# Will this change to a Trainium2 kernel pass its check?

The kernel runs 3 model parts in a row (internvit, dcn, santa) on the 8 cores of one Trainium2 chip. It is written with Tile and Bass and kept as a source tree under src/, which a build step joins into one file. The check builds it, runs it in the instruction-level simulator with the race detector on, and compares the outputs with a reference. The source before the change passes.

## The change

~~~diff
--- a/src/common/norm.py
+++ b/src/common/norm.py
@@ -6,6 +6,17 @@
     for i in range(n):
         ins = k.nc.vector.bn_stats(st[:, i, :], x[:, i * width : (i + 1) * width])
     return f.dve.tick(ins)
+def to_rows(k, f, bank, st, out, ready):
+    n = st.shape[0]
+    f.pe.wait(ready)
+    m = f.pe.tick(k.nc.tensor.transpose(bank[0:12, 0:n], st, k.c.identf[0:n, 0:n]))
+    f.act.wait(m)
+    return f.act.tick(k.nc.scalar.copy(out, bank[0:12, 0:n])), m
+def from_rows(k, f, bank, rows):
+    n = rows.shape[2]
+    for r in range(8):
+        ins = k.nc.tensor.transpose(bank[0:n, 12 * r : 12 * r + 12], rows[:, r, :], k.c.identf[0:12, 0:12])
+    return bank[0:n, 0:96].rearrange("p (r b c) -> p r b c", r=8, b=2), f.pe.tick(ins)
 def aggregate(k, f, mv, parts):
     for out, part in zip(mv, parts, strict=True):
         ins = k.nc.vector.bn_aggr(out, part)
--- a/src/dcn/cross0.py
+++ b/src/dcn/cross0.py
@@ -68,8 +68,7 @@
         z0, z1 = c.cross(const), c.deep(const)
         f.finish(z0, k.stream.slot("c0"))
         f.finish(z1, k.stream.slot("d1"), d.yT)
-        for t, a in ((d.hsA, 96), (d.hsBC, 160), (d.ysT, 192)):
-            f.finish(f.pool.tick(k.nc.gpsimd.memset(t[:, a : a + 12], 0.0)), t)
+        f.finish(f.pool.tick(k.nc.gpsimd.memset(d.hsBC[:, 160:172], 0.0)), d.hsBC)
         f.finish(c.crossed, pp[2], d.bc0, d.pk2, d.cols2)
         f.finish(c.hidden, pp[2], d.cols2)
         for m in out[2:]:
--- a/src/dcn/cross1.py
+++ b/src/dcn/cross1.py
@@ -3,7 +3,7 @@
 from src.dcn.rows import turn_own
 from src.internvit.feed import down
 from src.internvit.mlp import share_b
-from src.common.norm import statistics
+from src.common.norm import statistics, to_rows
 from src.common.pe import accumulate, turn
 from src.common.types import ACT, ALU, LOG_EXP, P
 class Second:
@@ -46,7 +46,7 @@
     def statistics(self):
         k, f, p = self.k, self.f, self.p
         self.taken = statistics(k, f, p.st[0 : p.rows], self.turned, p.blocks, self.rows)
-        f.finish(self.taken, p.hs_tile)
+        f.finish(self.taken, p.st_tile)
     def keep(self):
         k, f, p = self.k, self.f, self.p
         f.act.wait(self.rows, self.taken)
@@ -60,9 +60,14 @@
         a.product()
         a.evacuate()
         down(k, f, m, pp[3], None, range(6, 8))
-        for step in (a.total, a.hidden, a.turn, a.statistics, a.keep):
+        for step in (a.total, a.hidden, a.turn, a.statistics):
             step()
         out, _ = share(k, f, d.parts[1], pp[1:3])
+        f.pe.wait(a.summed)
+        rows, turned = to_rows(k, f, pp[0][:, 1, :], d.stA[0:96, :], d.stTA[0:12, :], a.taken)
+        f.finish(rows, d.stTA, pp[0])
+        f.finish(turned, d.stA)
+        a.keep()
         done = down(k, f, m, pp[3], None, range(8, 12))
         out, shared = share(k, f, d.parts[2], pp[1:3], *out)
         f.finish(done, m.hid, pp[3], k.stream.slot("down1"), k.stream.slot("down2"))
@@ -82,10 +87,9 @@
         turned = turn_own(k, f, m.y0A, m.y0rA, s.every0["A"], pp[1][:, 1, :])
         c.within(f).product()
         c.evacuate()
-        b.within(f).product(*shared)
-        c.turn()
         f.finish(c.crossed, pp[0])
         f.finish(turned, pp[1])
-        f.finish(c.rows, pp[3])
+        for mark in shared:
+            f.finish(mark, pp[3])
     return b, c
 
--- a/src/dcn/finish.py
+++ b/src/dcn/finish.py
@@ -1,10 +1,11 @@
-from src.common.norm import aggregate, inverse_root
+from src.common.norm import aggregate, from_rows, inverse_root, to_rows
 from src.common.pe import accumulate, blocks, turn
 from src.common.types import ALU, BF16, LOG_EXP, P
-def normalize(k, f, d, p):
+def normalize(k, f, d, p, stall, *ready):
     nc, r = k.nc, slice(0, p.rows)
     xp, mv, rs = p.xp[r], p.mv[r], p.rs[r]
-    m = aggregate(k, f, [mv[:, b, :] for b in range(p.blocks)], [p.stall[r, :, b, :] for b in range(p.blocks)])
+    f.dve.wait(*ready)
+    m = aggregate(k, f, [mv[:, b, :] for b in range(p.blocks)], [stall[r, :, b, :] for b in range(p.blocks)])
     root = inverse_root(k, f, rs, mv[:, :, 1], k.c.eps5[r], m)
     f.dve.wait(m)
     for b in range(p.blocks):
@@ -22,7 +23,7 @@
     m = f.dve.tick(k.nc.vector.tensor_copy(every[0 : p.rows, 0], p.y1[0 : p.rows]))
     f.finish(m, every, p.y1)
 def rows(k, f, d, p, banks, every):
-    ready = normalize(k, f, d, p)
+    ready = normalize(k, f, d, p, p.stall)
     for b in range(p.blocks):
         m, z = deep(k, f, d, p, b, banks[b], ready)
     f.finish(m, p.xp, p.hsall_tile, p.mv, p.rs, d.gn, p.y1)
@@ -33,20 +34,22 @@
     nc, pp, p = k.nc, k.arena.pp, d.parts[0]
     with k.flows.section("dcn_tokens") as f:
         bank = [pp[0][:, i, 0:P].bitcast(BF16).rearrange("p (m q) -> p m q", m=2) for i in range(2)]
-        y1T = d.ysT[:].bitcast(BF16)[:, 0:384].rearrange("p (m t) -> p m t", m=2)
-        st3 = d.ysT[:, 192:204].rearrange("p (b c) -> p b c", b=2)
-        ready = normalize(k, f, d, p)
+        stall, s1 = from_rows(k, f, pp[2][:, 0, :], d.stTallA[0:12])
+        ready = normalize(k, f, d, p, stall, s1)
+        f.finish(s1, d.stTallA, k.c.identf)
         made = [deep(k, f, d, p, b, pp[1][:, b, :], ready) for b in range(2)]
         for b, (m, z) in enumerate(made):
             f.pe.wait(m)
             t = f.pe.tick(turn(k, [bank[b][:, i, 0:96] for i in range(2)], blocks(p.y1[0:96, b, :], 2)))
             f.dve.wait(m)
-            sm = f.dve.tick(nc.vector.bn_stats(st3[0:96, b, :], p.y1[0:96, b, :]))
+            sm = f.dve.tick(nc.vector.bn_stats(d.st3[0:96, 6 * b : 6 * b + 6], p.y1[0:96, b, :]))
             f.act.wait(t)
-            ym = f.act.tick(nc.scalar.copy(y1T[:, :, p.block(b)], bank[b][:, :, 0:96]))
-        f.finish(sm, d.ysT)
-        f.finish(ym, d.ysT, pp[0])
-        f.finish(m, pp[1], p.xp, p.hsall_tile, p.mv, p.rs, d.gn, k.c.eps5)
+            ym = f.act.tick(nc.scalar.copy(d.y1T[:, :, p.block(b)], bank[b][:, :, 0:96]))
+        s3, turned = to_rows(k, f, pp[2][:, 1, :], d.st3[0:96, :], d.st3T[0:12, :], sm)
+        f.finish(s3, d.st3T, pp[2])
+        f.finish(turned, d.st3)
+        f.finish(ym, d.y1T, pp[0])
+        f.finish(m, pp[1], p.xp, p.mv, p.rs, d.gn, k.c.eps5)
         f.finish(sm, p.y1)
         f.finish(t, p.y1, k.c.ident)
         f.finish(z, p.hsall_tile, d.bn, d.bd3, k.stream.slot("d23"))
--- a/src/dcn/parts.py
+++ b/src/dcn/parts.py
@@ -10,13 +10,19 @@
         n, tiles = self.n, "A" if name == "A" else "BC"
         total, at, st = (n, 0, 0) if name == "A" else (SHARED[0], 192 * (name == "C"), 12 * (name == "C"))
         cols = slice(at, at + n)
-        for t in ("x1h", "x1all", "d2p", "d2got", "hs", "hsall"):
+        for t in ("x1h", "x1all", "d2p", "d2got"):
             setattr(self, t + "_tile", getattr(d, t + tiles))
         self.yT = d.yT[:, :, :, column : column + per]
         x = slice(2 * at, 2 * at + 2 * n)
         self.x1h = self.x1h_tile[:, x].rearrange("p (m q) -> p m q", m=2)
         self.x1all = self.x1all_tile[:, :, x].rearrange("p r (m q) -> p r m q", m=2)
         self.d2p, self.d2got = self.d2p_tile[:, :, cols], self.d2got_tile[:, :, cols]
+        if name == "A":
+            self.hs_tile, self.hsall_tile, self.st_tile = d.h2A, d.h2allA, d.stA
+            self.h2, self.h2all, self.st = d.h2A, d.h2allA, d.stA[:].rearrange("p (b c) -> p b c", b=2)
+            return
+        self.hs_tile = self.st_tile = d.hsBC
+        self.hsall_tile = d.hsallBC
         st = slice(total // 2 + st, total // 2 + st + 6 * blocks)
         self.st = self.hs_tile[:, st].rearrange("p (b c) -> p b c", b=blocks)
         self.stall = self.hsall_tile[:, :, st].rearrange("p r (b c) -> p r b c", b=blocks)
--- a/src/dcn/plan.py
+++ b/src/dcn/plan.py
@@ -12,7 +12,11 @@
     "gn": ([256], BF16, 69632),
     "bn": ([256], BF16, 70144),
     "bd3": ([256], BF16, 70656),
-    "ysT": ([204], F32, 71168),
+    "y1T": ([2, 192], BF16, 71168),
+    "stA": ([12], F32, 71936),
+    "st3": ([12], F32, 72000),
+    "stTA": ([96], F32, 58880),
+    "st3T": ([96], F32, 65024),
     "pk2": ([128], BF16, 72192),
     "cols2": ([47], F32, 72448),
     **parts("mv", lambda n, b: [b, 2], F32, 77504, 77536, 77632),
@@ -23,12 +27,13 @@
 }
 OVER_UP = {
     "x1allBC": ([8, 640], BF16, 0),
-    "hsallA": ([8, 108], F32, 10240),
+    "h2allA": ([8, 192], BF16, 10240),
     "hsallBC": ([8, 178], F32, 13696),
     "d2gotBC": ([8, 320], BF16, 19392),
     "d2pA": ([8, 192], BF16, 24512),
     "d2pBC": ([8, 320], BF16, 27584),
 }
+OVER_WO = {"stTallA": ([8, 96], F32, 0), "st3all": ([8, 96], F32, 3072)}
 OVER_C0 = {
     **parts("x2", lambda n, b: [2, 8 * n], F32, 0, 1536, 3072),
     "xpA": ([2, 256], F32, 4096),
@@ -36,7 +41,7 @@
 }
 LATER = {
     **parts("y1", lambda n, b: [b, 256], BF16, 40960, 41984, 43008),
-    "hsA": ([108], F32, 43520),
+    "h2A": ([192], BF16, 43520),
     "hsBC": ([178], F32, 43968),
     "xpC": ([1, 256], F32, 63488),
 }
--- a/src/santa/mlp.py
+++ b/src/santa/mlp.py
@@ -3,21 +3,25 @@
 from src.common.pe import turn
 from src.common.types import BF16, P
 from src.santa.down import down
-from src.santa.up import Norm, spread, token_block, up
-def run_up(k, s, b, c):
+from src.santa.up import Norm, spread, statistics, up
+def run_up(k, d, s, b, c):
     pp, nc = k.arena.pp, k.nc
     with k.flows.section("santa_up") as f:
         for p in (b, c):
             p.within(f)
-        norm = Norm(k, f, s, spread(k, f, s, pp[2], b.evacuate), pp[2])
+        ready = statistics(k, f, s, pp[2][:, 1, 256:512], d.st3all)
+        b.product()
+        c.turn()
+        b.evacuate()
+        norm = Norm(k, f, s, spread(k, f, s, pp[2], *ready), pp[2])
         banks = [pp[i // 2][:, i % 2, :].rearrange("p (m q) -> p m q", m=2) for i in range(4)]
         between = {2: [b.turn], 3: [c.statistics, b.statistics], 5: [c.keep, b.keep]}
         between[10] = [lambda: b.total(b.kept), lambda: c.total(c.kept), b.hidden, c.hidden]
         hid, done = up(k, f, s, norm, banks, between)
-        tokens = s.ys[:].bitcast(BF16).rearrange("p r c -> p (r c)")
+        blocks = s.yall[:].rearrange("p r m t -> p (r m) t")
         for i in range(2):
-            m = f.dve.tick(nc.vector.tensor_copy(s.res[:, i, :], tokens[:, bass.ds(k.pid // 2 * 408 + k.pid % 2 * 192 + 1632 * i, 192)]))
-        f.finish(m, s.res, s.ys)
+            m = f.dve.tick(nc.vector.tensor_copy(s.res[:, i : i + 1, :], blocks[:, bass.ds(k.pid + 8 * i, 1), :]))
+        f.finish(m, s.res, s.yall)
         f.finish(norm.last, pp[2], s.mv)
         f.finish(norm.h[15], s.tt, s.rs, k.c.eps5)
         f.finish(hid, pp[0], pp[1], s.hid, k.tail.cols)
@@ -40,11 +44,11 @@
         for n in range(4):
             b, g = n // 2, n % 2
             bank = pp[n // 2][:, n % 2, :].bitcast(BF16)[0:96, :]
-            blocks = [token_block(s, j)[:, 96 * b : 96 * b + 96] for j in range(8 * g, 8 * g + 8)]
+            blocks = [s.yall[:, j // 2, j % 2, 96 * b : 96 * b + 96] for j in range(8 * g, 8 * g + 8)]
             t = f.pe.tick(turn(k, [bank[:, P * i : P * i + P] for i in range(8)], blocks))
             lane, copy = ((f.dve, nc.vector.tensor_copy), (f.act, nc.scalar.copy))[n % 2]
             lane.wait(t)
             m = lane.tick(copy(s.every1["A"][0:96, b, 1024 * g : 1024 * g + 1024], bank))
             f.finish(m, s.every1["A"], pp[0], pp[1])
-        f.finish(t, s.ys, k.c.ident)
+        f.finish(t, s.yall, k.c.ident)
 
--- a/src/santa/plan.py
+++ b/src/santa/plan.py
@@ -8,7 +8,7 @@
     "y2b1": ([128], BF16, 58112),
     "bd": ([256], BF16, 72640),
     "hid": ([8, 192], BF16, 77824),
-    "ys": ([8, 204], F32, 81408),
+    "yall": ([8, 2, 192], BF16, 81920),
 }
 OVER_Y = {"every0A": ([8, 512], BF16, 0)}
 OVER_UP = {
--- a/src/santa/up.py
+++ b/src/santa/up.py
@@ -1,15 +1,17 @@
 from src.santa import config as cfg
-from src.common.norm import aggregate, inverse_root
-from src.common.types import ACT, ALU, BF16, GELU, P
-def token_block(s, j):
-    return s.ys[:].bitcast(BF16)[:, j // 2, 192 * (j % 2) : 192 * (j % 2) + 192]
-def spread(k, f, s, bank, beside):
+from src.common.norm import aggregate, from_rows, inverse_root
+from src.common.types import ACT, ALU, GELU, P
+def statistics(k, f, s, bank, rows):
+    stall, m = from_rows(k, f, bank, rows[0:12])
+    f.finish(m, rows)
+    f.dve.wait(m)
+    m = aggregate(k, f, [s.mv[0:96, b, :] for b in range(2)], [stall[:, :, b, :] for b in range(2)])
+    r = inverse_root(k, f, s.rs[0:96], s.mv[0:96, :, 1], k.c.eps5[0:96], m)
+    k.nc.scalar.preload_act_table_set(GELU)
+    return m, r
+def spread(k, f, s, bank, *ready):
     nc, c = k.nc, k.c
-    m = aggregate(k, f, [s.mv[0:96, b, :] for b in range(2)], [s.ys[0:96, :, 192 + 6 * b : 198 + 6 * b] for b in range(2)])
-    r = inverse_root(k, f, s.rs[0:96], s.mv[0:96, :, 1], c.eps5[0:96], m)
-    nc.scalar.preload_act_table_set(GELU)
-    beside()
-    f.pe.wait(m, r)
+    f.pe.wait(*ready)
     for i in range(2):
         for b in range(2):
             col = s.mv[0:96, b, 0:1] if i == 0 else s.rs[0:96, b : b + 1]
@@ -22,7 +24,7 @@
         k, f, s, nc, n = self.k, self.f, self.s, self.k.nc, len(self.h)
         t = s.tt[:, n % 4, :]
         f.dve.wait(self.spread, self.h[n - 4] if n > 3 else None)
-        m = f.dve.tick(nc.vector.tensor_tensor(t, token_block(s, j), self.rows[:, 0, 0:192], ALU.subtract))
+        m = f.dve.tick(nc.vector.tensor_tensor(t, s.yall[:, j // 2, j % 2, :], self.rows[:, 0, 0:192], ALU.subtract))
         f.dve.wait(m)
         m = self.last = f.dve.tick(nc.vector.tensor_tensor(t, t, self.rows[:, 1, 0:192], ALU.mult))
         f.act.wait(m)
--- a/src/schedule.py
+++ b/src/schedule.py
@@ -10,7 +10,7 @@
 from src.santa import mlp as smlp
 from src.santa.down import reduce
 from src.setup import arrivals, setup
-SEMS = 25
+SEMS = 27
 def run(k):
     v, m, d, s = setup(k)
     pp, tiles = k.arena.pp, arrivals(v, m, d, s)
@@ -40,14 +40,15 @@
     vmlp.total_a(k, m)
     line.gather((d.yT, m.y0A, "R p j q -> S p R j q"))
 def dcn(k, line, m, d, s):
-    gather = lambda n, p: line.gather((getattr(d, n + "all" + p), getattr(d, n + ("h" if n == "x1" else "") + p), "R p c -> S p R c"))
+    gather = lambda out, mine: line.gather((out, mine, "R p c -> S p R c"))
     swap = lambda p: line.swap((getattr(d, "d2got" + p), getattr(d, "d2p" + p), "R p s c -> s p R c"))
     cross0.run(k, d, m)
-    gather("x1", "A"), swap("A")
+    gather(d.x1allA, d.x1hA), swap("A")
     cross1.run_a(k, d, m)
-    gather("hs", "A"), gather("x1", "BC")
+    gather(d.stTallA[0:12], d.stTA[0:12]), gather(d.h2allA, d.h2A), gather(d.x1allBC, d.x1hBC)
     finish.run_a(k, d, s)
-    line.gather((s.ys, d.ysT, "R p c -> S p R c"))
+    gather(d.st3all[0:12], d.st3T[0:12])
+    line.gather((s.yall, d.y1T, "R p m t -> S p R m t"))
     tokens_sent = line.keep_count()
     swap("BC")
     others = cross1.others(k, d, m, s)
@@ -57,8 +58,8 @@
         k.stream.behind_sends(f, "sd3")
     vmlp.total_b(k, m)
     line.to_first(own_rows(s, m, "A"))
-    smlp.run_up(k, s, *others)
-    gather("hs", "BC")
+    smlp.run_up(k, d, s, *others)
+    gather(d.hsallBC, d.hsBC)
 def small_loads(k, f, d, s):
     b_down = k.ins[santa.N + "b_down"]
     weights.load_columns(k, f, d)
--- a/src/setup.py
+++ b/src/setup.py
@@ -14,7 +14,7 @@
     k.stream.plan(vit.loads(ins) + dcn.loads(ins) + santa.loads(ins), SLOTS)
     place, over = k.arena.place, k.arena.over_slots
     v, m, d, s = place("vit", vplan.ENTER), place("mlp", vplan.MLP), place("dcn", dplan.PLACES), place("santa", splan.PLACES)
-    more = [(d, place("dcn2", dplan.LATER)), (d, over("dcn3", dplan.OVER_UP, 2, 4)), (d, over("dcn4", dplan.OVER_C0, 10))]
+    more = [(d, place("dcn2", dplan.LATER)), (d, over("dcn3", dplan.OVER_UP, 2, 4)), (d, over("dcn4", dplan.OVER_C0, 10)), (d, over("dcn5", dplan.OVER_WO, 1))]
     more += [(s, place("santa2", splan.OVER_Y)), (s, over("santa3", splan.OVER_UP, 2, 4))]
     more += [(s, over(f"santa_{n}", places, n)) for n, places in splan.OVER_SLOTS.items()]
     for layer, tensors in more:
@@ -29,6 +29,6 @@
     k.tail = Pack(k, dcn.COLUMNS + santa.COLUMNS, d.pk2, d.cols2)
     return v, m, d, s
 def arrivals(v, m, d, s):
-    parts = [d.yT, *(getattr(d, n + p) for n in ("x1all", "d2got", "hsall") for p in ("A", "BC"))]
-    return [v.srall, v.gotA, v.gotB, m.hA1, m.hB, m.gA, m.gB, *parts, s.ys, *s.every0.values(), *s.every1.values(), s.got0, s.got1, *s.every2a, *s.every2b]
+    parts = [d.yT, *(getattr(d, n + p) for n in ("x1all", "d2got") for p in ("A", "BC")), d.h2allA, d.hsallBC, d.stTallA, d.st3all]
+    return [v.srall, v.gotA, v.gotB, m.hA1, m.hB, m.gA, m.gB, *parts, s.yall, *s.every0.values(), *s.every1.values(), s.got0, s.got1, *s.every2a, *s.every2b]
 
~~~

## Review

The diff places new tiles in src/dcn/plan.py: stTA at 58880, st3T at 65024, y1T, stA and st3 from 71168 on, h2A at 43520, and in OVER_WO stTallA and st3all, which the setup.py hunk puts over slot 1. Which other tiles of this plan lie on those bytes, and under which group is each placed?

~~~text
$ cat -n src/dcn/plan.py | sed -n '1,60p'
1	from src.common.types import BF16, F32
2	PER = {"A": 24, "B": 24, "C": 16}
3	def parts(name, shape, dtype, *at):
4	    return {name + p: (shape(per, per // 16 + per // 24), dtype, a) for (p, per), a in zip(PER.items(), at, strict=True)}
5	PLACES = {
6	    "yT": ([8, 8, 64], BF16, 0),
7	    **parts("own", lambda n, b: [2, 8 * n], BF16, 55296, 56064, 56832),
8	    **parts("x1", lambda n, b: [2, 8 * n], F32, 57344, 63488, 62464),
9	    "x1hA": ([384], BF16, 65536),
10	    "x1hBC": ([640], BF16, 66304),
11	    **parts("h1", lambda n, b: [2, 8 * n], BF16, 67584, 68352, 69120),
12	    "gn": ([256], BF16, 69632),
13	    "bn": ([256], BF16, 70144),
14	    "bd3": ([256], BF16, 70656),
15	    "ysT": ([204], F32, 71168),
16	    "pk2": ([128], BF16, 72192),
17	    "cols2": ([47], F32, 72448),
18	    **parts("mv", lambda n, b: [b, 2], F32, 77504, 77536, 77632),
19	    **parts("rs", lambda n, b: [b], F32, 77568, 77600, 77792),
20	    "bc0": ([2], F32, 77728),
21	    "d2gotA": ([8, 192], BF16, 77824),
22	    "x1allA": ([8, 384], BF16, 81920),
23	}
24	OVER_UP = {
25	    "x1allBC": ([8, 640], BF16, 0),
26	    "hsallA": ([8, 108], F32, 10240),
27	    "hsallBC": ([8, 178], F32, 13696),
28	    "d2gotBC": ([8, 320], BF16, 19392),
29	    "d2pA": ([8, 192], BF16, 24512),
30	    "d2pBC": ([8, 320], BF16, 27584),
31	}
32	OVER_C0 = {
33	    **parts("x2", lambda n, b: [2, 8 * n], F32, 0, 1536, 3072),
34	    "xpA": ([2, 256], F32, 4096),
35	    "xpB": ([2, 256], F32, 6144),
36	}
37	LATER = {
38	    **parts("y1", lambda n, b: [b, 256], BF16, 40960, 41984, 43008),
39	    "hsA": ([108], F32, 43520),
40	    "hsBC": ([178], F32, 43968),
41	    "xpC": ([1, 256], F32, 63488),
42	}
~~~

The read shows x1A ending at 57344 plus 1536 = 58880, x1B at 63488 plus 1536 = 65024, where stTA and st3T begin; x1hA begins at 65536. Other plans were not shown. The diff's setup hunk uses place and over_slots; which plans and slots use those bytes, and who defines them?

~~~text
$ grep -rnE '\], (F32|BF16|U8|I32|FP8)[A-Z0-9]*, [0-9]+|def (place|over|over_slots|finish|gather|swap|launch|section|keep_count|within|plan|load|slot|turn_own|share|down|share_b)\(|SLOT|SEMS|_AT =|BASE' src
src/internvit/norm2.py:44:    def finish(self):
src/internvit/feed.py:23:def down(k, f, m, pair, hid, blocks=range(16)):
src/internvit/mlp.py:66:def share_b(k, f, m, pair, done):
src/internvit/plan.py:3:    "xnT": ([8, 1024], BF16, 0),
src/internvit/plan.py:4:    **{f"xs{i}": ([2, 1024], BF16, 16384 + 4096 * i) for i in range(4)},
src/internvit/plan.py:5:    "raw": ([4, 512], F32, 16384),
src/internvit/plan.py:6:    "rsb": ([2, 512], F32, 32768),
src/internvit/plan.py:7:    "xl": ([1024], BF16, 36864),
src/internvit/plan.py:8:    "pT": ([4, 512], BF16, 81920),
src/internvit/plan.py:9:    "rc": ([512], F32, 86016),
src/internvit/plan.py:10:    "wraw": ([3, 8, 128], BF16, 38912),
src/internvit/plan.py:11:    "ws": ([3, 8, 128], BF16, 45056),
src/internvit/plan.py:12:    "qa": ([2, 1024], BF16, 51200),
src/internvit/plan.py:13:    "ka": ([2, 1024], BF16, 55296),
src/internvit/plan.py:14:    "va": ([2, 8, 128], BF16, 59392),
src/internvit/plan.py:15:    "srall": ([8, 128], BF16, 63488),
src/internvit/plan.py:16:    "mixa": ([512], BF16, 63488),
src/internvit/plan.py:17:    "mixb": ([512], BF16, 64512),
src/internvit/plan.py:18:    "gotA": ([8, 64], BF16, 65536),
src/internvit/plan.py:19:    "gotB": ([8, 64], BF16, 66560),
src/internvit/plan.py:20:    "xo": ([1024], BF16, 67584),
src/internvit/plan.py:21:    "xb": ([8, 128], F32, 69632),
src/internvit/plan.py:22:    "lift": ([384], BF16, 69632),
src/internvit/plan.py:23:    "head": ([384], BF16, 70400),
src/internvit/plan.py:24:    "tail": ([384], F32, 71168),
src/internvit/plan.py:25:    "sr": ([128], BF16, 72704),
src/internvit/plan.py:26:    "bsel": ([8, 9], BF16, 72960),
src/internvit/plan.py:27:    "rscol": ([8], F32, 73120),
src/internvit/plan.py:28:    "lnv": ([1], F32, 73152),
src/internvit/plan.py:29:    "t9": ([3, 3], BF16, 73184),
src/internvit/plan.py:30:    "pk1": ([128], BF16, 73984),
src/internvit/plan.py:31:    "gain": ([8], F32, 74496),
src/internvit/plan.py:32:    "gb": ([2, 8], BF16, 74592),
src/internvit/plan.py:33:    "cols1": ([64], F32, 74656),
src/internvit/plan.py:34:    "cols1b": ([64], BF16, 74912),
src/internvit/plan.py:35:    "brow": ([3, 128], BF16, 75168),
src/internvit/plan.py:36:    "st6": ([2, 6], F32, 76000),
src/internvit/plan.py:37:    "mr": ([3], F32, 76064),
src/internvit/plan.py:38:    "mneg": ([2, 4, 72], BF16, 76512),
src/internvit/plan.py:39:    "beat": ([1], F32, 76128),
(158 lines in all)
~~~

The list stopped at 40 lines inside src/internvit/plan.py, so it showed ENTER tiles on those bytes but neither over_slots nor slot 1. From place, over_slots, gather, keep_count and finish in the diff: which files define them, and where are SEMS and SLOTS set?

~~~text
$ grep -rnE 'def (place|over|over_slots|finish|gather|swap|to_first|section|keep_count|wait|tick|slot|behind_sends|run_a|others|__init__)\(|SLOTS( =|\b.*import)|SEMS|OVER_WO|place_all|preload_act|identf' src
src/internvit/norm2.py:6:    def __init__(self, k, f, v, m, name, stats, helper):
src/internvit/norm2.py:44:    def finish(self):
src/internvit/feed.py:5:    def __init__(self, k, f, m, half):
src/internvit/mlp.py:10:        nc.scalar.preload_act_table_set(GELU)
src/internvit/mlp.py:24:        nc.scalar.preload_act_table_set(LOG_EXP)
src/internvit/mlp.py:33:        nc.scalar.preload_act_table_set(GELU)
src/internvit/attend.py:7:    def __init__(self, k, v, maxbufs, scorebanks, mixbanks):
src/internvit/qkv.py:23:    def __init__(self, k, f, v):
src/internvit/ln1.py:14:    k.nc.scalar.preload_act_table_set(LOG_EXP)
src/internvit/ln1.py:93:    def __init__(self, k, f, v):
src/schedule.py:13:SEMS = 25
src/schedule.py:20:    with k.x.line(SEMS, [t[:] for t in tiles]) as line:
src/dcn/parts.py:6:    def __init__(self, d, name, per, blocks, column):
src/dcn/cross0.py:12:    def __init__(self, k, f, d, p, before=None):
src/dcn/finish.py:32:def run_a(k, d, s):
src/dcn/finish.py:56:        k.nc.scalar.preload_act_table_set(LOG_EXP)
src/dcn/cross1.py:10:    def __init__(self, k, d, p, product_bank, sum_bank, rows_bank):
src/dcn/cross1.py:45:        f.finish(self.rows, p.x2, k.c.identf)
src/dcn/cross1.py:55:def run_a(k, d, m):
src/dcn/cross1.py:58:        k.nc.scalar.preload_act_table_set(LOG_EXP)
src/dcn/cross1.py:74:def others(k, d, m, s):
src/common/params.py:3:    def __init__(self, k, names, raw, cols, colsb=None):
src/common/arena.py:14:    def __init__(self, nc, stack):
src/common/arena.py:23:    def over_slots(self, layer, places, slot, n=1):
src/common/arena.py:27:    def place(self, layer, places, area=WORK_AT, limit=WORK_BYTES):
src/common/flow.py:5:    def __init__(self, eng, sem, section):
src/common/flow.py:7:    def tick(self, ins):
src/common/flow.py:11:    def wait(self, *marks):
src/common/flow.py:17:    def __init__(self, done, lanes, section):
src/common/flow.py:25:    def finish(self, mark, *tensors):
src/common/flow.py:32:    def __init__(self, tc):
src/common/flow.py:39:    def section(self, name):
src/common/stream.py:2:    def __init__(self, tc, arena):
src/common/stream.py:11:    def slot(self, key):
src/common/stream.py:28:    def behind_sends(self, flow, upto):
src/common/consts.py:4:    "identf": ([P], F32, 0),
src/common/consts.py:20:        m = f.pool.tick(nc.gpsimd.memset(c.identf[:], 1.0))
src/common/consts.py:22:        m = f.pool.tick(nc.gpsimd.affine_select(out=c.identf[:], in_=c.identf[:], compare_op=ALU.is_equal, fill=0.0, base=0, pattern=[[-1, P]], channel_multiplier=1))
src/common/consts.py:24:        nc.vector.tensor_copy(c.ident[:], c.identf[:])
src/common/consts.py:32:        nc.vector.tensor_add(c.invs[:], c.identf[:, 6:7].broadcast_to([P, P]), c.identf[:, 7:8].broadcast_to([P, P]))
(59 lines in all)
~~~

The grep named src/common/arena.py lines 14 to 27 for placing, src/common/flow.py for waits and src/schedule.py line 13 for SEMS; the definition of gather was not shown. How does the arena place layers on slots, and which bytes is slot 1?

~~~text
$ cat -n src/common/arena.py | sed -n '1,60p'
1	from types import SimpleNamespace
2	from concourse import mybir
3	from src.common.types import BF16, F32, P
4	SLOTS, SLOT_BYTES = 15, 8192
5	CONST_BYTES = 1536
6	LATE_SLOTS, LATE_AT = 4, 8192
7	RING_AT = 0
8	CONST_AT = RING_AT + SLOTS * SLOT_BYTES
9	WORK_AT = CONST_AT + CONST_BYTES
10	WORK_BYTES = 86 * 1024
11	TOTAL = WORK_AT + WORK_BYTES
12	SIZE = {F32: 4, BF16: 2}
13	class Arena:
14	    def __init__(self, nc, stack):
15	        self.nc = nc
16	        base = -(-nc.sbuf_base // 32) * 32
17	        stack.enter_context(nc.sbuf_tensor("arena", [P, TOTAL + 32], mybir.dt.uint8))
18	        assert base + TOTAL <= nc.sbuf_usable_end
19	        self.base = base
20	        self.ring = [self._at(f"ring{i}", [SLOT_BYTES // 2], BF16, RING_AT + i * SLOT_BYTES) for i in range(SLOTS)]
21	        self.ring += [self._at(f"ring{SLOTS + i}", [SLOT_BYTES // 2], BF16, WORK_AT + LATE_AT + i * SLOT_BYTES) for i in range(LATE_SLOTS)]
22	        self.pp = [nc.alloc_psum_tensor(f"pp{i}", [P, 2, 512], F32) for i in range(4)]
23	    def over_slots(self, layer, places, slot, n=1):
24	        return self.place(layer, places, RING_AT + slot * SLOT_BYTES, n * SLOT_BYTES)
25	    def _at(self, name, free, dtype, offset):
26	        return self.nc.alloc_sbuf_tensor_at(name, [P, *free], dtype, offset=self.base + offset)
27	    def place(self, layer, places, area=WORK_AT, limit=WORK_BYTES):
28	        out = SimpleNamespace()
29	        for name, (free, dtype, offset) in places.items():
30	            size = SIZE[dtype]
31	            for n in free:
32	                size *= n
33	            assert offset % 32 == 0 and offset + size <= limit, (layer, name, offset, size)
34	            setattr(out, name, self._at(f"{layer}_{name}", free, dtype, area + offset))
35	        return out
~~~

From the same grep, src/common/flow.py holds tick, wait and finish. What does finish record for a tile, and what then orders the next owner of the same bytes?

~~~text
$ cat -n src/common/flow.py | sed -n '1,60p'
1	from contextlib import contextmanager
2	ENGINES = ("pe", "act", "dve", "pool", "sp")
3	SETS = 3
4	class Lane:
5	    def __init__(self, eng, sem, section):
6	        self.eng, self.sem, self.section, self.n, self.seen = eng, sem, section, 0, {}
7	    def tick(self, ins):
8	        ins.then_inc(self.sem, 1)
9	        self.n += 1
10	        return (self.sem, self.n, self.section)
11	    def wait(self, *marks):
12	        for mark in marks:
13	            if mark is not None and mark[2] == self.section and self.seen.get(id(mark[0]), 0) < mark[1]:
14	                self.seen[id(mark[0])] = mark[1]
15	                self.eng.wait_ge(mark[0], mark[1])
16	class Flow:
17	    def __init__(self, done, lanes, section):
18	        self.done, self.lanes, self.section, self.loads = done, lanes, section, {}
19	        for name, lane in lanes.items():
20	            setattr(self, name, lane)
21	    def load(self, lane, sem, out, in_):
22	        lane.eng.dma_start(out=out, in_=in_).then_inc(sem, 16)
23	        self.loads[sem] = self.loads.get(sem, 0) + 16
24	        return (sem, self.loads[sem], self.section)
25	    def finish(self, mark, *tensors):
26	        self.done.setdefault(mark[:2], []).extend(t[:] for t in tensors)
27	    def end(self, *tensors, lanes=ENGINES):
28	        for name in lanes:
29	            if self.lanes[name].n:
30	                self.finish((self.lanes[name].sem, self.lanes[name].n), *tensors)
31	class Flows:
32	    def __init__(self, tc):
33	        nc = tc.nc
34	        self.tc, self.count = tc, 0
35	        self.engines = dict(pe=nc.tensor, act=nc.scalar, dve=nc.vector, pool=nc.gpsimd, sp=nc.sync)
36	        shared = dict(pool=tc.alloc_semaphore("pool"), sp=None)
37	        self.sems = [shared | {e: tc.alloc_semaphore(f"{e}{i}") for e in ENGINES[:3]} for i in range(SETS)]
38	    @contextmanager
39	    def section(self, name):
40	        sems = self.sems[self.count % SETS]
41	        self.count += 1
42	        done = {}
43	        flow = Flow(done, {e: Lane(self.engines[e], sems[e], self.count) for e in ENGINES}, self.count)
44	        with self.tc.tile_critical(name=name, done=done):
45	            yield flow
46	            for lane in flow.lanes.values():
47	                if lane.n:
48	                    done.setdefault((lane.sem, lane.n), [])
49	            for sem, n in flow.loads.items():
50	                done.setdefault((sem, n), [])
~~~

arena.py lines 4, 7 and 23-24 put a slot n at 8192*n of the ring, and flow.py line 13 drops marks of another section. Hazards to settle: stTallA and st3all over slot 1, pp[3], now released in dcn_others on the shared marks, tiles at 58880 and 65024, SEMS. From setup.py in the diff: which loads are planned over the slots, and in what order?

~~~text
$ cat -n src/setup.py | sed -n '1,40p'
1	from types import SimpleNamespace
2	from src.common.params import Pack
3	from src.dcn import config as dcn
4	from src.dcn import plan as dplan
5	from src.dcn.parts import PARTS, Part
6	from src.internvit import config as vit
7	from src.internvit import plan as vplan
8	from src.santa import config as santa
9	from src.santa import plan as splan
10	SLOTS = [*range(19), 0, 12, 9]
11	def setup(k):
12	    ins, slots = k.ins, k.stream.sems
13	    k.sems = SimpleNamespace(x=slots[10:14], own=[slots[14], slots[4]], w=slots[15:18], early=slots[18], late=slots[9], tail=slots[2], rows=slots[3])
14	    k.stream.plan(vit.loads(ins) + dcn.loads(ins) + santa.loads(ins), SLOTS)
15	    place, over = k.arena.place, k.arena.over_slots
16	    v, m, d, s = place("vit", vplan.ENTER), place("mlp", vplan.MLP), place("dcn", dplan.PLACES), place("santa", splan.PLACES)
17	    more = [(d, place("dcn2", dplan.LATER)), (d, over("dcn3", dplan.OVER_UP, 2, 4)), (d, over("dcn4", dplan.OVER_C0, 10))]
18	    more += [(s, place("santa2", splan.OVER_Y)), (s, over("santa3", splan.OVER_UP, 2, 4))]
19	    more += [(s, over(f"santa_{n}", places, n)) for n, places in splan.OVER_SLOTS.items()]
20	    for layer, tensors in more:
21	        vars(layer).update(vars(tensors))
22	    for n in ("y2a", "y2b", "every2a", "every2b"):
23	        setattr(s, n, [getattr(s, n + i) for i in "01"])
24	    d.parts = [Part(d, *p) for p in PARTS]
25	    s.every0, s.every1 = ({p: getattr(s, n + p) for p in parts} for n, parts in (("every0", "AB"), ("every1", "ABC")))
26	    k.stream.beat = v.beat
27	    v.xs = [getattr(v, f"xs{i}") for i in range(4)]
28	    k.late = Pack(k, vit.LATE, v.pk1, v.cols1, v.cols1b)
29	    k.tail = Pack(k, dcn.COLUMNS + santa.COLUMNS, d.pk2, d.cols2)
30	    return v, m, d, s
31	def arrivals(v, m, d, s):
32	    parts = [d.yT, *(getattr(d, n + p) for n in ("x1all", "d2got", "hsall") for p in ("A", "BC"))]
33	    return [v.srall, v.gotA, v.gotB, m.hA1, m.hB, m.gA, m.gB, *parts, s.ys, *s.every0.values(), *s.every1.values(), s.got0, s.got1, *s.every2a, *s.every2b]
~~~

From the run_a and others hunks of the diff in src/dcn/cross1.py: which banks do product, evacuate, turn, keep, statistics and total use, which marks do they wait on, and which finish calls cover the banks?

~~~text
$ cat -n src/dcn/cross1.py | sed -n '1,80p'
1	from src.dcn import config as cfg
2	from src.dcn.cross0 import product, share
3	from src.dcn.rows import turn_own
4	from src.internvit.feed import down
5	from src.internvit.mlp import share_b
6	from src.common.norm import statistics
7	from src.common.pe import accumulate, turn
8	from src.common.types import ACT, ALU, LOG_EXP, P
9	class Second:
10	    def __init__(self, k, d, p, product_bank, sum_bank, rows_bank):
11	        self.k, self.d, self.p = k, d, p
12	        self.z1, self.z2, self.turned = p.two(product_bank), sum_bank[:, 0 : p.n], rows_bank[0 : p.rows, 0 : 256 * p.blocks]
13	    def within(self, f):
14	        self.f = f
15	        return self
16	    def product(self, *free):
17	        k, f, p = self.k, self.f, self.p
18	        f.pe.wait(*free)
19	        self.z = product(k, f, self.z1, k.stream.view("c1"), lambda j: p.x1all[:, j // 2, j % 2, :], 16)
20	        f.finish(self.z, p.x1all_tile, k.stream.slot("c1"))
21	    def evacuate(self):
22	        k, f, p, nc = self.k, self.f, self.p, self.k.nc
23	        f.dve.wait(self.z)
24	        for m in range(2):
25	            t = f.dve.tick(nc.vector.scalar_tensor_tensor(p.x2[:, m, :], self.z1[:, m, :], k.tail.col(cfg.N + "b_c1", m), p.own[:, m, :], ALU.add, ALU.mult))
26	        f.dve.wait(t)
27	        self.read = t
28	        self.crossed = f.dve.tick(nc.vector.tensor_add(p.x2[:], p.x2[:], p.x1[:]))
29	        f.finish(self.crossed, p.x1, p.own, p.x2, self.d.cols2)
30	    def total(self, *free):
31	        k, f, p = self.k, self.f, self.p
32	        f.pe.wait(*free)
33	        self.shares = f.pe.tick(accumulate(k, self.z2, ((k.c.ident[:], p.d2got[:, r, :]) for r in range(8))))
34	        f.finish(self.shares, p.d2got_tile)
35	    def hidden(self):
36	        k, f, p = self.k, self.f, self.p
37	        f.act.wait(self.shares)
38	        self.summed = f.act.tick(k.nc.scalar.activation(p.h2[:], self.z2, ACT.Relu, bias=k.tail.col(cfg.N + "b_d2", 0)))
39	        f.finish(self.summed, p.hs_tile, self.d.cols2)
40	    def turn(self, *free):
41	        k, f, p = self.k, self.f, self.p
42	        f.pe.wait(self.crossed, *free)
43	        out = [self.turned[:, 256 * b + P * m : 256 * b + P * m + P] for b in range(p.blocks) for m in range(2)]
44	        self.rows = f.pe.tick(turn(k, out, [p.x2[:, m, p.block(b)] for b in range(p.blocks) for m in range(2)], exact=True))
45	        f.finish(self.rows, p.x2, k.c.identf)
46	    def statistics(self):
47	        k, f, p = self.k, self.f, self.p
48	        self.taken = statistics(k, f, p.st[0 : p.rows], self.turned, p.blocks, self.rows)
49	        f.finish(self.taken, p.hs_tile)
50	    def keep(self):
51	        k, f, p = self.k, self.f, self.p
52	        f.act.wait(self.rows, self.taken)
53	        self.kept = f.act.tick(k.nc.scalar.copy(p.xp[0 : p.rows].rearrange("p b c -> p (b c)"), self.turned))
54	        f.finish(self.kept, p.xp)
55	def run_a(k, d, m):
56	    pp = k.arena.pp
57	    with k.flows.section("dcn_second_a") as f:
58	        k.nc.scalar.preload_act_table_set(LOG_EXP)
59	        a = Second(k, d, d.parts[0], pp[0][:, 0, :], pp[0][:, 1, :], pp[0][:, 0, :]).within(f)
60	        a.product()
61	        a.evacuate()
62	        down(k, f, m, pp[3], None, range(6, 8))
63	        for step in (a.total, a.hidden, a.turn, a.statistics, a.keep):
64	            step()
65	        out, _ = share(k, f, d.parts[1], pp[1:3])
66	        done = down(k, f, m, pp[3], None, range(8, 12))
67	        out, shared = share(k, f, d.parts[2], pp[1:3], *out)
68	        f.finish(done, m.hid, pp[3], k.stream.slot("down1"), k.stream.slot("down2"))
69	        for o in out[2:]:
70	            f.finish(o, pp[1], pp[2])
71	        for mark in (a.summed, a.kept):
72	            f.finish(mark, pp[0])
73	        f.finish(shared, k.stream.slot("d23"), k.c.ident)
74	def others(k, d, m, s):
75	    pp = k.arena.pp
76	    b = Second(k, d, d.parts[1], *[pp[3][:, 0, :]] * 3)
77	    c = Second(k, d, d.parts[2], pp[0][:, 0, :], *[pp[3][:, 1, :]] * 2)
78	    with k.flows.section("dcn_others") as f:
79	        done = down(k, f, m, pp[3], None, range(12, 16))
80	        f.finish(done, m.hid, k.stream.slot("down3"))
~~~

From the SEMS and gather hunks of the diff in src/schedule.py: in what order do the sections, sends, keep_count and behind_sends stand?

~~~text
$ cat -n src/schedule.py | sed -n '1,80p'
1	import concourse.bass as bass
2	from src.common import consts
3	from src.common.types import P
4	from src.dcn import cross0, cross1, finish, weights
5	from src.internvit import enter, half_b, ln1, qkv
6	from src.internvit import mlp as vmlp
7	from src.internvit.attend import Attend
8	from src.outputs import store
9	from src.santa import config as santa
10	from src.santa import mlp as smlp
11	from src.santa.down import reduce
12	from src.setup import arrivals, setup
13	SEMS = 25
14	def run(k):
15	    v, m, d, s = setup(k)
16	    pp, tiles = k.arena.pp, arrivals(v, m, d, s)
17	    att = Attend(k, v, (pp[0], pp[3]), [pp[2][:, i, :] for i in range(2)], [pp[1][:, i, :] for i in range(2)])
18	    ln1.padding(k, v)
19	    consts.make(k)
20	    with k.x.line(SEMS, [t[:] for t in tiles]) as line:
21	        internvit(k, line, v, m, d, s, att)
22	        dcn(k, line, m, d, s)
23	        tokens(k, line, m, d, s)
24	def internvit(k, line, v, m, d, s, att):
25	    ln1.statistics(k, v, lambda f, *ready: qkv.prepare(k, f, v, *ready))
26	    line.gather((v.srall[0 : ln1.ROWS], v.sr[0 : ln1.ROWS], "R p c -> S p R c"))
27	    ln1.own_rows(k, v)
28	    enter.run(k, v, att)
29	    enter.to_owners(line, v.mixa, v.gotA)
30	    line.settle()
31	    half_b.run(k, v, m, att)
32	    line.to_sibling(m.hA1[:], m.hA[:])
33	    enter.to_owners(line, v.mixb, v.gotB)
34	    line.settle()
35	    vmlp.first(k, v, m, lambda f: weights.fold(k, f), lambda f: small_loads(k, f, d, s))
36	    line.to_sibling(m.hB[:, 1], m.hB[:, 0])
37	    line.settle()
38	    line.to_sibling(m.gA[:], m.sA[:])
39	    vmlp.second_up(k, m)
40	    vmlp.total_a(k, m)
41	    line.gather((d.yT, m.y0A, "R p j q -> S p R j q"))
42	def dcn(k, line, m, d, s):
43	    gather = lambda n, p: line.gather((getattr(d, n + "all" + p), getattr(d, n + ("h" if n == "x1" else "") + p), "R p c -> S p R c"))
44	    swap = lambda p: line.swap((getattr(d, "d2got" + p), getattr(d, "d2p" + p), "R p s c -> s p R c"))
45	    cross0.run(k, d, m)
46	    gather("x1", "A"), swap("A")
47	    cross1.run_a(k, d, m)
48	    gather("hs", "A"), gather("x1", "BC")
49	    finish.run_a(k, d, s)
50	    line.gather((s.ys, d.ysT, "R p c -> S p R c"))
51	    tokens_sent = line.keep_count()
52	    swap("BC")
53	    others = cross1.others(k, d, m, s)
54	    line.to_sibling(m.gB[:], m.sB[:])
55	    line.settle(tokens_sent)
56	    with k.flows.section("santa_load") as f:
57	        k.stream.behind_sends(f, "sd3")
58	    vmlp.total_b(k, m)
59	    line.to_first(own_rows(s, m, "A"))
60	    smlp.run_up(k, s, *others)
61	    gather("hs", "BC")
62	def small_loads(k, f, d, s):
63	    b_down = k.ins[santa.N + "b_down"]
64	    weights.load_columns(k, f, d)
65	    own = [(s.bd[:, P * i : P * i + P], b_down[bass.ds(k.spid * P + 1024 * i, P)]) for i in range(2)]
66	    f.finish(weights.load_rows(k, f, d, *own), s.bd)
67	def rows(s, p):
68	    every = s.every1[p.name]
69	    return lambda r: every[0 : p.rows, r], p.y1[0 : p.rows], every
70	def own_rows(s, m, half):
71	    every = s.every0[half]
72	    return lambda r: every[:, r], getattr(m, "y0r" + half)[:], every
73	def tokens(k, line, m, d, s):
74	    a, b, c = d.parts
75	    smlp.own_rows(k, s, m)
76	    line.to_first(own_rows(s, m, "B"))
77	    for what in ("0A", "0B"):
78	        store(k, s, what)
79	    smlp.run_down(k, s, 0)
80	    line.swap((s.got0, s.part0, "R p s t -> s p R t"))
~~~

cross1.py line 20 releases slot c1 with each product. The diff moves b.product from dcn_others to santa_up, and schedule.py lines 56-57 put behind_sends up to sd3 between them. From Flow and stream.plan: how does a load pick its slot, and when is it issued?

~~~text
$ cat -n src/common/stream.py | sed -n '1,60p'
1	class Stream:
2	    def __init__(self, tc, arena):
3	        self.arena = arena
4	        self.sems = [tc.alloc_semaphore(f"slot_{i}") for i in range(len(arena.ring))]
5	        self.keys, self.loads, self.slots, self.marks = [], {}, {}, {}
6	        self.next = 0
7	    def plan(self, loads, slots):
8	        for (key, parts), slot in zip(loads, slots, strict=True):
9	            self.keys.append(key)
10	            self.loads[key], self.slots[key] = parts, slot
11	    def slot(self, key):
12	        return self.arena.ring[self.slots[key]]
13	    def view(self, key, part=0):
14	        at = 0
15	        for i, (_, (a, b)) in enumerate(self.loads[key]):
16	            if i == part:
17	                return self.slot(key)[:, at : at + a * b].rearrange("p (a b) -> p a b", a=a)
18	            at += a * b
19	    def issue(self, flow, upto, credit=None):
20	        flow.sp.wait(credit)
21	        last = self.keys.index(upto)
22	        while self.next <= last:
23	            key = self.keys[self.next]
24	            for part, (src, _) in enumerate(self.loads[key]):
25	                self.marks[key] = flow.load(flow.sp, self.sems[self.slots[key]], self.view(key, part), src)
26	            flow.finish(self.marks[key], self.slot(key))
27	            self.next += 1
28	    def behind_sends(self, flow, upto):
29	        m = flow.pool.tick(flow.pool.eng.memset(self.beat[:], 0.0))
30	        flow.finish(m, self.beat)
31	        self.issue(flow, upto, m)
32	    def ready(self, lane, key):
33	        lane.wait(self.marks[key])
~~~

setup.py line 14 plans the loads of vit, dcn and santa in that order over SLOTS of line 10. From the plans of place: which tiles of the santa plan lie on slot 1 and at 58880 or 65024?

~~~text
$ grep -rnE '^' src/santa/plan.py
1:from src.common.types import BF16, F32
2:PLACES = {
3:    "part0": ([8, 192], BF16, 51200),
4:    "part1": ([8, 192], BF16, 54272),
5:    "y2a0": ([128], BF16, 57344),
6:    "y2a1": ([128], BF16, 57600),
7:    "y2b0": ([128], BF16, 57856),
8:    "y2b1": ([128], BF16, 58112),
9:    "bd": ([256], BF16, 72640),
10:    "hid": ([8, 192], BF16, 77824),
11:    "ys": ([8, 204], F32, 81408),
12:}
13:OVER_Y = {"every0A": ([8, 512], BF16, 0)}
14:OVER_UP = {
15:    "every1B": ([8, 2, 256], BF16, 0),
16:    "mv": ([2, 2], F32, 10240),
17:    "rs": ([2], F32, 10272),
18:    "res": ([2, 192], BF16, 10304),
19:    "every1C": ([8, 1, 256], BF16, 19392),
20:    "tt": ([4, 192], F32, 24512),
21:}
22:OVER_SLOTS = {
23:    6: {"got0": ([8, 192], BF16, 0), "got1": ([8, 192], BF16, 3072)},
24:    7: {"every0B": ([8, 512], BF16, 0)},
25:    8: {"h": ([16, 192], BF16, 0)},
26:    11: {"every1A": ([2, 2048], BF16, 0)},
27:    1: {f"every2{h}{i}": ([8, 128], BF16, 2048 * (2 * "ab".index(h) + i)) for h in "ab" for i in range(2)},
28:}
~~~

setup.py line 14 takes loads from three config modules, and the slots of c1 and of sd3 depend on their positions. Which keys does each loads function list, in what order?

~~~text
$ grep -rnE 'def loads|LOADS|"(c0|c1|d1|d23|sd3|up|down|sd|su)[0-9]*"|f"(up|down|sd|su|d|c|w|q|sup)[a-z]*\{|slot\(|behind_sends|"hid"|"y0|"sA"|"sB"|"gA"|"gB"|"hA|"hB' src
src/main.py:14:    for n in ("c0", "c1", "d1", "d2", "d3"):
src/internvit/config.py:12:def loads(ins):
src/internvit/config.py:14:    out = [(f"wo{j}", [(rows("w_o")[:, 4 * j : 4 * j + 4, :], (4, D))]) for j in range(2)]
src/internvit/config.py:15:    out += [(f"up{j}", [(rows("w_up")[:, 4 * (j % 2) : 4 * (j % 2) + 4, D * (j // 2) : D * (j // 2) + D], (4, D))]) for j in range(4)]
src/internvit/config.py:16:    out += [(f"down{j}", [(rows("w_down")[:, 4 * j : 4 * j + 4, :], (4, D))]) for j in range(4)]
src/internvit/feed.py:11:        w = [k.stream.view(f"up{g // 2 * 2 + i}") for i in range(2)]
src/internvit/feed.py:27:        w = k.stream.view(f"down{j // 4}")
src/internvit/mlp.py:9:        k.stream.behind_sends(f, "sd0")
src/internvit/mlp.py:20:                f.finish(o, v.gotB, k.stream.slot("wo0"), k.stream.slot("wo1"))
src/internvit/mlp.py:34:        f.finish(up.done[3], m.hA, m.hA1, *(k.stream.slot(f"up{j}") for j in range(4)))
src/internvit/mlp.py:42:        f.finish(done, m.hid, *(k.stream.slot(f"down{j}") for j in range(4)))
src/internvit/mlp.py:50:        f.finish(down(k, f, m, pp[3], up.out, range(3)), pp[3], k.stream.slot("down0"))
src/internvit/mlp.py:51:        f.finish(up.done[3], m.hB, *(k.stream.slot(f"up{j}") for j in range(4)))
src/internvit/half_b.py:19:        k.stream.behind_sends(f, "d23")
src/internvit/half_b.py:34:        f.finish(a.projected, k.stream.slot("wo0"), k.stream.slot("wo1"))
src/internvit/plan.py:42:    "hA": ([8, 64], BF16, 79872),
src/internvit/plan.py:43:    "hA1": ([8, 64], BF16, 80896),
src/internvit/plan.py:54:    "sA": ([8, 64], BF16, 49152),
src/internvit/plan.py:55:    "sB": ([8, 64], BF16, 50176),
src/internvit/plan.py:56:    "hid": ([16, 128], BF16, 51200),
src/internvit/plan.py:57:    "y0A": ([8, 64], BF16, 60416),
src/internvit/plan.py:58:    "y0rA": ([512], BF16, 61440),
src/internvit/plan.py:59:    "y0B": ([8, 64], BF16, 60416),
src/internvit/plan.py:60:    "y0rB": ([512], BF16, 59392),
src/internvit/plan.py:61:    "hB": ([2, 8, 64], BF16, 67584),
src/internvit/plan.py:64:    "gA": ([8, 64], BF16, 77824),
src/internvit/plan.py:65:    "gB": ([8, 64], BF16, 57344),
src/internvit/enter.py:9:        k.stream.issue(f, "c0")
src/internvit/ln1.py:36:        k.stream.issue(f, "up0")
src/schedule.py:57:        k.stream.behind_sends(f, "sd3")
src/schedule.py:72:    return lambda r: every[:, r], getattr(m, "y0r" + half)[:], every
src/dcn/config.py:4:def loads(ins):
src/dcn/config.py:6:    out = [(n, [(rows("w_" + n), (16, 256))]) for n in ("c0", "d1", "c1")]
src/dcn/config.py:7:    return out + [("d23", [(rows("w_d2"), (2, 1024)), (rows("w_d3"), (8, 256))])]
src/dcn/cross0.py:20:        m = product(k, f, self.z[0], k.stream.view("c0"), self.rhs, 8)
src/dcn/cross0.py:32:        m = product(k, f, self.z[1], k.stream.view("d1"), self.rhs, 8)
src/dcn/cross0.py:40:    nc, w, out = k.nc, k.stream.view("d23", 0), []
src/dcn/cross0.py:59:        f.finish(down(k, f, m, pp[3], None, range(3, 6)), m.hid, pp[3], k.stream.slot("down0"), k.stream.slot("down1"))
src/dcn/cross0.py:69:        f.finish(z0, k.stream.slot("c0"))
src/dcn/cross0.py:70:        f.finish(z1, k.stream.slot("d1"), d.yT)
(64 lines in all)
~~~

The key grep put c1 third in dcn after ten vit keys, so position 12; santa/plan.py line 27 has every2 on slot 1; stream.py lines 21-27 load the keys not yet issued, up to sd3. setup.py line 10 ends with 0, 12, 9. From loads in setup.py: which santa keys stand there, and is one put in slot 12 before santa_up?

~~~text
$ cat -n src/santa/config.py | sed -n '1,24p'
1	N = "santa_"
2	EPS = 1e-5
3	T = 192
4	COLUMNS = [N + n for n in ("g_m", "b_m", "b_up")]
5	def loads(ins):
6	    rows = lambda n: ins[N + n].rearrange("(k p) c -> p k c", p=128)
7	    out = [(f"su{j}", [(rows("w_up")[:, 4 * j : 4 * j + 4, :], (4, 1024))]) for j in range(4)]
8	    return out + [(f"sd{j}", [(rows("w_down")[:, 2 * j : 2 * j + 2, :], (2, 2048))]) for j in range(4)]
~~~

santa/config.py answered: su0-su3 then sd0-sd3. Two vit plus eight more keys, then c0, d1, c1, d23, put c1 at index 12 and sd2 at 20; setup.py line 10 gives both slot 12. santa_load issues sd2 before santa_up runs the moved b.product. Still unread: gather's semaphore count, the lines of parts.py after the hunk, part of the mlp plan. Does the changed kernel compute B from sd2?

## Verdict

1. The change moves b.product from dcn_others to run_up (santa_up). cross1.py line 19 reads k.stream.view("c1").
2. Slots: internvit/config.py lines 14-16 list 2+4+4 = 10 keys; dcn/config.py lines 6-7 add c0, d1, c1, d23, so c1 has index 12. santa/config.py lines 7-8 put su0-su3 at 14-17, sd0-sd3 at 18-21. setup.py line 10 gives indices 12 and 20 slot 12: c1 and sd2.
3. Before, both products ran in dcn_others, ahead of santa_load. Now c.product alone releases c1 there; schedule.py lines 56-57 issue keys up to sd3, sd2 included, and santa_up comes afterwards. stream.py lines 11-12 return the same ring tensor for both keys, so ordering makes b.product wait for the load, not precede it.
4. Sizes match: 16*256 = 2*2048 = 4096 elements. The read is of written, likely finite weights, but of santa's w_down. B's cross output is wrong.
5. Closed: stTA begins at x1A's end, 57344+1536 = 58880; st3T at 63488+1536 = 65024, ending before x1hA at 65536. In run_a, PE waits a.summed before to_rows overwrites pp[0]'s second bank (line 38 reads it).
6. Open: slot 1's release and every2 (splan line 27) are likely ordered by Tile; SEMS 27, part of the mlp plan and the rest of parts.py were not read. Step 3 weighs most.

Forecast: wrong values.

## The check

~~~text
tile_stack_internvit_dcn_santa.py: 37 modules, 1754 lines
Relative error of output 0 in the simulator: 2.665e-03
Relative error of output 1 in the simulator: 2.645e-01
Relative error of output 2 in the simulator: 5.110e-03
E   AssertionError: relative error 2.644665e-01 > 2e-2 in output 1
E   assert 0.26446653931905556 < 0.02
1 failed
~~~

## Finding the cause

The run answered: error 0.264 in output 1 alone, while outputs 0 and 2 are within bounds. sd2 in slot 12 ahead of b.product is the standing explanation. Which lines of the changed src/dcn/cross1.py form others, and what is shared there?

~~~text
$ cat -n src/dcn/cross1.py | sed -n '76,98p'
76	        for mark in (a.summed, a.kept):
77	            f.finish(mark, pp[0])
78	        f.finish(shared, k.stream.slot("d23"), k.c.ident)
79	def others(k, d, m, s):
80	    pp = k.arena.pp
81	    b = Second(k, d, d.parts[1], *[pp[3][:, 0, :]] * 3)
82	    c = Second(k, d, d.parts[2], pp[0][:, 0, :], *[pp[3][:, 1, :]] * 2)
83	    with k.flows.section("dcn_others") as f:
84	        done = down(k, f, m, pp[3], None, range(12, 16))
85	        f.finish(done, m.hid, k.stream.slot("down3"))
86	        shared = share_b(k, f, m, pp[3], done)
87	        turned = turn_own(k, f, m.y0A, m.y0rA, s.every0["A"], pp[1][:, 1, :])
88	        c.within(f).product()
89	        c.evacuate()
90	        f.finish(c.crossed, pp[0])
91	        f.finish(turned, pp[1])
92	        for mark in shared:
93	            f.finish(mark, pp[3])
94	    return b, c
~~~

From run_up in the diff: which lines stand around b.product in the changed src/santa/mlp.py?

~~~text
$ cat -n src/santa/mlp.py | sed -n '1,40p'
1	import concourse.bass as bass
2	from src.dcn.rows import turn_own
3	from src.common.pe import turn
4	from src.common.types import BF16, P
5	from src.santa.down import down
6	from src.santa.up import Norm, spread, statistics, up
7	def run_up(k, d, s, b, c):
8	    pp, nc = k.arena.pp, k.nc
9	    with k.flows.section("santa_up") as f:
10	        for p in (b, c):
11	            p.within(f)
12	        ready = statistics(k, f, s, pp[2][:, 1, 256:512], d.st3all)
13	        b.product()
14	        c.turn()
15	        b.evacuate()
16	        norm = Norm(k, f, s, spread(k, f, s, pp[2], *ready), pp[2])
17	        banks = [pp[i // 2][:, i % 2, :].rearrange("p (m q) -> p m q", m=2) for i in range(4)]
18	        between = {2: [b.turn], 3: [c.statistics, b.statistics], 5: [c.keep, b.keep]}
19	        between[10] = [lambda: b.total(b.kept), lambda: c.total(c.kept), b.hidden, c.hidden]
20	        hid, done = up(k, f, s, norm, banks, between)
21	        blocks = s.yall[:].rearrange("p r m t -> p (r m) t")
22	        for i in range(2):
23	            m = f.dve.tick(nc.vector.tensor_copy(s.res[:, i : i + 1, :], blocks[:, bass.ds(k.pid + 8 * i, 1), :]))
24	        f.finish(m, s.res, s.yall)
25	        f.finish(norm.last, pp[2], s.mv)
26	        f.finish(norm.h[15], s.tt, s.rs, k.c.eps5)
27	        f.finish(hid, pp[0], pp[1], s.hid, k.tail.cols)
28	        f.finish(c.summed, pp[3])
29	        f.finish(done, s.h, *(k.stream.slot(f"su{j}") for j in range(4)))
30	        f.end(k.c.identf, k.c.ident, lanes=("pe",))
31	def own_rows(k, s, vm):
32	    with k.flows.section("vit_rows") as f:
33	        f.finish(turn_own(k, f, vm.y0B, vm.y0rB, s.every0["B"], k.arena.pp[2][:, 0, :]), k.arena.pp[2])
34	def run_down(k, s, i):
35	    pp = k.arena.pp
36	    with k.flows.section(f"santa_down{i}") as f:
37	        z, out = down(k, f, s, i, [pp[j // 2][:, j % 2, :] for j in range(4)])
38	        for m in out:
39	            f.finish(m, pp[0], pp[1])
40	        f.finish(z, s.hid, *(k.stream.slot(f"sd{j}") for j in range(4)))
~~~

From share_b, imported by cross1.py line 5, and vmlp.total_b in schedule.py, which runs between dcn_others and santa_up: which bank does each use, and what marks does share_b return?

~~~text
$ cat -n src/internvit/mlp.py | sed -n '1,80p'
1	from src.internvit import config as cfg
2	from src.internvit.feed import Up, down
3	from src.internvit.norm2 import Half
4	from src.common.types import ACT, ALU, GELU, LOG_EXP, wide
5	def first(k, v, m, fold, beside):
6	    nc, pp = k.nc, k.arena.pp
7	    k.pid = nc.vector.partition_id()
8	    with k.flows.section("vit_mlp_a") as f:
9	        k.stream.behind_sends(f, "sd0")
10	        nc.scalar.preload_act_table_set(GELU)
11	        b = Half(k, f, v, m, "B", pp[3][:, 1, 0:128], f.dve)
12	        up = Up(k, f, m, "A")
13	        for g in range(4):
14	            up.part(g, 0)
15	        for g in range(4):
16	            up.part(g, 1)
17	            up.gelu(g)
18	            if g == 2:
19	                o = b.project(pp[3][:, 0, :].rearrange("p (k q) -> p k q", k=8))
20	                f.finish(o, v.gotB, k.stream.slot("wo0"), k.stream.slot("wo1"))
21	                b.residual()
22	                f.sp.wait(o, b.x2m)
23	                beside(f)
24	        nc.scalar.preload_act_table_set(LOG_EXP)
25	        down(k, f, m, pp[2], up.out, range(2))
26	        b.mean()
27	        b.center()
28	        down(k, f, m, pp[2], up.out, range(2, 5))
29	        b.variance()
30	        b.finish()
31	        b.carry()
32	        fold(f)
33	        nc.scalar.preload_act_table_set(GELU)
34	        f.finish(up.done[3], m.hA, m.hA1, *(k.stream.slot(f"up{j}") for j in range(4)))
35	        f.finish(b.rsm, pp[3], k.c.eps6)
36	        f.finish(b.sqm, m.xhB)
37	        f.finish(b.varied, m.xhB, m.sqB, m.rsB, k.c.ones)
38	        f.finish(b.carried, m.rsB, m.cB, m.x2B, v.xb, m.db)
39	        f.finish(up.out[3], pp[0], pp[1])
40	        done = down(k, f, m, pp[2], up.out, range(5, 16))
41	        share_a(k, f, m, pp[2], done, b.carried)
42	        f.finish(done, m.hid, *(k.stream.slot(f"down{j}") for j in range(4)))
43	def second_up(k, m):
44	    pp = k.arena.pp
45	    with k.flows.section("vit_up_b") as f:
46	        up = Up(k, f, m, "B")
47	        for g in range(4):
48	            up.part(g)
49	            up.gelu(g)
50	        f.finish(down(k, f, m, pp[3], up.out, range(3)), pp[3], k.stream.slot("down0"))
51	        f.finish(up.done[3], m.hB, *(k.stream.slot(f"up{j}") for j in range(4)))
52	        f.finish(up.out[3], m.hid, k.late.cols, pp[0], pp[1])
53	def share_a(k, f, m, pair, done, carried):
54	    nc = k.nc
55	    out = pair[:].rearrange("p b (m q) -> p (b m) q", m=4)
56	    ls = wide(k.late.block(cfg.N + "ls_m", cfg.KB), cfg.OWN)
57	    c, x2, s = m.cA, m.x2A, m.sA
58	    f.dve.wait(done, carried)
59	    sent = f.dve.tick(nc.vector.tensor_mul(s[:], out[:, :, 64:128], ls))
60	    f.finish(sent, s)
61	    t = f.dve.tick(nc.vector.tensor_mul(c[:], out[:, :, 0:64], ls))
62	    f.dve.wait(t)
63	    o = f.dve.tick(nc.vector.tensor_add(c[:], c[:], x2[:]))
64	    f.finish(o, c, x2, pair, k.late.cols)
65	    return sent
66	def share_b(k, f, m, pair, done):
67	    nc, dve, act = k.nc, [], []
68	    f.dve.wait(done)
69	    f.act.wait(done)
70	    for bank in (0, 1):
71	        mine, his = slice(4 * bank, 4 * bank + 4), range(4 - 4 * bank, 8 - 4 * bank)
72	        out = [pair[:, i, :].rearrange("p (m q) -> p m q", m=4) for i in (bank, 1 - bank)]
73	        f.dve.wait(*act)
74	        ls = wide(k.late.block(cfg.N + "ls_m", cfg.KB)[:, mine], cfg.OWN)
75	        dve.append(f.dve.tick(nc.vector.tensor_mul(m.cB[:, mine, :], out[0][:, :, 0:64], ls)))
76	        f.act.wait(*dve[:bank])
77	        for i, j in enumerate(his):
78	            ins = nc.scalar.activation(m.sB[:, j, :], out[1][:, i, 64:128], ACT.Identity, scale=k.late.col(cfg.N + "ls_m", j))
79	        act.append(f.act.tick(ins))
80	    f.finish(dve[1], m.cB, pair, k.late.cols)
~~~

The diff makes stall of A a PSUM view and gathers st3T into st3all, both new for A only, while output 1 fails. Which lines use c1, x1all and shared marks over the whole of src/, to see whether any other reader or order touches B?

~~~text
$ grep -rnE 'view\(|"c1"|shared|stream\.(issue|behind_sends|ready)|x1all' src
src/main.py:14:    for n in ("c0", "c1", "d1", "d2", "d3"):
src/internvit/norm2.py:17:        w = [k.stream.view("wo0"), k.stream.view("wo1")]
src/internvit/feed.py:11:        w = [k.stream.view(f"up{g // 2 * 2 + i}") for i in range(2)]
src/internvit/feed.py:27:        w = k.stream.view(f"down{j // 4}")
src/internvit/mlp.py:9:        k.stream.behind_sends(f, "sd0")
src/internvit/half_b.py:19:        k.stream.behind_sends(f, "d23")
src/internvit/enter.py:9:        k.stream.issue(f, "c0")
src/internvit/ln1.py:36:        k.stream.issue(f, "up0")
src/schedule.py:46:    gather(d.x1allA, d.x1hA), swap("A")
src/schedule.py:48:    gather(d.stTallA[0:12], d.stTA[0:12]), gather(d.h2allA, d.h2A), gather(d.x1allBC, d.x1hBC)
src/schedule.py:58:        k.stream.behind_sends(f, "sd3")
src/dcn/parts.py:13:        for t in ("x1h", "x1all", "d2p", "d2got"):
src/dcn/parts.py:18:        self.x1all = self.x1all_tile[:, :, x].rearrange("p r (m q) -> p r m q", m=2)
src/dcn/config.py:6:    out = [(n, [(rows("w_" + n), (16, 256))]) for n in ("c0", "d1", "c1")]
src/dcn/cross0.py:20:        m = product(k, f, self.z[0], k.stream.view("c0"), self.rhs, 8)
src/dcn/cross0.py:32:        m = product(k, f, self.z[1], k.stream.view("d1"), self.rhs, 8)
src/dcn/cross0.py:40:    nc, w, out = k.nc, k.stream.view("d23", 0), []
src/dcn/cross0.py:47:        shared = f.pe.tick(ins)
src/dcn/cross0.py:49:        lane.wait(shared)
src/dcn/cross0.py:53:    f.finish(shared, p.h1)
src/dcn/cross0.py:54:    return out, shared
src/dcn/cross0.py:65:        out, shared = share(k, f, a.p, pp[0:2], a.hidden, const)
src/dcn/cross0.py:76:        f.finish(shared, k.stream.slot("d23"), k.c.ident)
src/dcn/plan.py:26:    "x1allA": ([8, 384], BF16, 81920),
src/dcn/plan.py:29:    "x1allBC": ([8, 640], BF16, 0),
src/dcn/finish.py:15:    w3, out, r = k.stream.view("d23", 1), bank[0 : p.rows, 0:256], slice(0, p.rows)
src/dcn/weights.py:6:        w = k.stream.view(key)
src/dcn/weights.py:7:        k.stream.ready(f.dve, key)
src/dcn/cross1.py:19:        self.z = product(k, f, self.z1, k.stream.view("c1"), lambda j: p.x1all[:, j // 2, j % 2, :], 16)
src/dcn/cross1.py:20:        f.finish(self.z, p.x1all_tile, k.stream.slot("c1"))
src/dcn/cross1.py:72:        out, shared = share(k, f, d.parts[2], pp[1:3], *out)
src/dcn/cross1.py:78:        f.finish(shared, k.stream.slot("d23"), k.c.ident)
src/dcn/cross1.py:86:        shared = share_b(k, f, m, pp[3], done)
src/dcn/cross1.py:92:        for mark in shared:
src/common/flow.py:36:        shared = dict(pool=tc.alloc_semaphore("pool"), sp=None)
src/common/flow.py:37:        self.sems = [shared | {e: tc.alloc_semaphore(f"{e}{i}") for e in ENGINES[:3]} for i in range(SETS)]
src/common/stream.py:13:    def view(self, key, part=0):
src/common/stream.py:25:                self.marks[key] = flow.load(flow.sp, self.sems[self.slots[key]], self.view(key, part), src)
src/common/exchange.py:69:        with self.k.tc.collective(replica_groups=GROUPS, sems=n, shared_outs=outs) as cc:
src/setup.py:32:    parts = [d.yT, *(getattr(d, n + p) for n in ("x1all", "d2got") for p in ("A", "BC")), d.h2allA, d.hsallBC, d.stTallA, d.st3all]
(42 lines in all)
~~~

The lines showed no order that keeps c1 past santa_load: mlp.py line 13 runs b.product after it, and the grep lists the single issue up to sd3 at schedule.py line 58. Lines of total_b were not shown, nor the marks share_b returns. Does output 1 recover with b.product back beside c.product and the rest of the change kept?

The check names output 1, relative error 0.264, against bound 0.02. The diff moved b.product from dcn_others to santa_up (src/santa/mlp.py line 13). c1 stands at index 12 of the planned keys and sd2 at index 20; src/setup.py line 10 gives both slot 12. Within dcn_others c.product releases slot c1 (cross1.py line 20); santa_load then issues the remaining keys, sd1 to sd3 (schedule.py line 58), so sd2 overwrites c1. Section santa_up follows, and view("c1") names the same ring tensor, so b.product multiplies x1all of B by santa's w_down. The run named no race; the error shows in the values. The cure runs b.product in dcn_others after share_b's marks and lets b.z release pp[3].

~~~diff
--- a/src/dcn/cross1.py
+++ b/src/dcn/cross1.py
@@ -87,9 +87,9 @@
         turned = turn_own(k, f, m.y0A, m.y0rA, s.every0["A"], pp[1][:, 1, :])
         c.within(f).product()
         c.evacuate()
+        b.within(f).product(*shared)
         f.finish(c.crossed, pp[0])
         f.finish(turned, pp[1])
-        for mark in shared:
-            f.finish(mark, pp[3])
+        f.finish(b.z, pp[3])
     return b, c
 
--- a/src/santa/mlp.py
+++ b/src/santa/mlp.py
@@ -10,7 +10,6 @@
         for p in (b, c):
             p.within(f)
         ready = statistics(k, f, s, pp[2][:, 1, 256:512], d.st3all)
-        b.product()
         c.turn()
         b.evacuate()
         norm = Norm(k, f, s, spread(k, f, s, pp[2], *ready), pp[2])
~~~

The kernel should build and pass: output 1 should fall below 2e-2, likely to some 5e-3 or less as in the other outputs, and outputs 0 and 2 should stay near 2.7e-3 and 5.1e-3. No race is likely, since b.product waits for the marks of share_b.

~~~text
tile_stack_internvit_dcn_santa.py: 37 modules, 1753 lines
Relative error of output 0 in the simulator: 2.665e-03
Relative error of output 1 in the simulator: 4.486e-03
Relative error of output 2 in the simulator: 5.110e-03
1 passed
~~~

The fix was run again with one part left out at a time (lines of the changed kernel):
- src/dcn/cross1.py:90: needed; without it: E   AttributeError: 'dcn_cross1__Second' object has no attribute 'z'. Did you mean: 'z1'?
- src/dcn/cross1.py:92: not needed, the check passes without it.
- src/santa/mlp.py:13: needed; without it: E   AssertionError: relative error 2.644665e-01 > 2e-2 in output 1

What is left of the fix, which passes:

~~~diff
--- a/src/dcn/cross1.py
+++ b/src/dcn/cross1.py
@@ -87,6 +87,7 @@
         turned = turn_own(k, f, m.y0A, m.y0rA, s.every0["A"], pp[1][:, 1, :])
         c.within(f).product()
         c.evacuate()
+        b.within(f).product(*shared)
         f.finish(c.crossed, pp[0])
         f.finish(turned, pp[1])
         for mark in shared:
--- a/src/santa/mlp.py
+++ b/src/santa/mlp.py
@@ -10,7 +10,6 @@
         for p in (b, c):
             p.within(f)
         ready = statistics(k, f, s, pp[2][:, 1, 256:512], d.st3all)
-        b.product()
         c.turn()
         b.evacuate()
         norm = Norm(k, f, s, spread(k, f, s, pp[2], *ready), pp[2])
~~~

## Why

In src/setup.py line 10, SLOTS gives index 12 and index 20 of the planned keys, c1 and sd2, the same slot 12. The change moved b.product, which multiplies by c1, from dcn_others to santa_up. Between them in src/schedule.py, the section santa_load issues the remaining keys up to sd3, sd2 among them, so b.product read sd2 through view("c1"), and output 1 came out at error 0.264. With b.product back in dcn_others the error was 4.486e-03; with the call in santa_up left in as well it was 0.264 again. The runs isolate the place of b.product; that it read sd2 there follows from the source. Here, all products by c1 stood ahead of the load of sd2 wherever the check passed, and one stood behind it where output 1 exceeded its bound.

Read before the verdict: src/dcn/plan.py:1-60, src/common/arena.py:1-60, src/common/flow.py:1-60, src/setup.py:1-40, src/dcn/cross1.py:1-80, src/schedule.py:1-80, src/common/stream.py:1-60, src/santa/config.py:1-24.
